# Will this change to a Trainium2 kernel pass its check?

The kernel runs 3 model parts in a row (w2v, aftf, olmo1) on the 8 cores of one Trainium2 chip. It is written with Tile and Bass and kept as a source tree under src/, which a build step joins into one file. The check builds it, runs it in the instruction-level simulator with the race detector on, and compares the outputs with a reference. The source before the change passes.

## The change

~~~diff
--- a/src/common/mlp.py
+++ b/src/common/mlp.py
@@ -44,7 +44,7 @@
             s.last(e, out, a.pair[3])
             banks.give(e.tick(copy(out[:, r0 : r0 + nr, T * (j % 4) : T * (j % 4) + T], ps.rearrange("p (s t) -> p s t", t=T))))
             yield
-def run(K, p, ups=(), downs=(), beside=None, loads=(), each=1):
+def run(K, p, ups=(), downs=(), beside=None, loads=(), every=1):
     a = K.A
     with section(K, f"mlp_{p.hid}_{len(ups)}{len(downs)}") as s:
         banks = Banks(K, s)
@@ -54,6 +54,6 @@
             for _ in steps:
                 if banks.i == 1:
                     K.stream.put(K, s, loads, (s.pe, 1))
-                for _ in range(each if beside else 0):
+                if beside and banks.i % every == 0:
                     beside.step()
 
--- a/src/olmo1/down.py
+++ b/src/olmo1/down.py
@@ -5,20 +5,25 @@
     nc.gpsimd.memset(f[:, :], 0.0)
     nc.gpsimd.affine_select(out=f[:, :], in_=f[:, :], pattern=[[-1, 224]], compare_op=ALU.not_equal, fill=1.0, base=96, channel_multiplier=1)
     nc.gpsimd.tensor_copy(b[:, :], f[:, :])
-def run(K, i):
+def run(K, q):
     nc, a = K.nc, K.A
-    sel, res, y, out = a["sel"], a["res3"], a[f"y3_{i}"], a.bank(4 + 2 * i)[:, 0:256]
-    with section(K, f"down_olmo1_{i}") as s:
-        for r in range(4):
-            nc.tensor.matmul(out, lhsT=sel[:, 96 - 32 * r : 224 - 32 * r], rhs=res[:, 4 * i + r, :], start=r == 0, stop=False)
-        for j in range(8):
-            hid, c = a[f"hid3_d{j // 2}"], 256 * (j % 2) + 128 * i
-            for r in range(8):
-                dn = a[f"dn{j // 4}{r // 4}"]
-                step = nc.tensor.matmul(out, lhsT=hid[:, r, c : c + 128], rhs=dn[:, r % 4, j % 4, :], start=False, stop=j == 7 and r == 7)
-                s.last(s.pe, hid, dn)
-        s.dve.wait(s.pe.tick(step))
-        s.dve.tick(nc.vector.tensor_copy(y[:, :], out))
-        s.last(s.pe, sel, res)
-        s.last(s.dve, y, a.pair[2 + i])
+    sel, res, hid = a["sel"], a["res3"], a[f"hid3_d{q}"]
+    with section(K, f"down_olmo1_{q}") as s:
+        for i in range(2):
+            out = a.bank(4 + 2 * i)[:, 0:256]
+            for r in range(4 if q == 0 else 0):
+                nc.tensor.matmul(out, lhsT=sel[:, 96 - 32 * r : 224 - 32 * r], rhs=res[:, 4 * i + r, :], start=r == 0, stop=False)
+                s.last(s.pe, sel, res)
+            for j in (2 * q, 2 * q + 1):
+                c = 256 * (j % 2) + 128 * i
+                for r in range(8):
+                    dn = a[f"dn{j // 4}{r // 4}"]
+                    step = nc.tensor.matmul(out, lhsT=hid[:, r, c : c + 128], rhs=dn[:, r % 4, j % 4, :], start=False, stop=j == 7 and r == 7)
+                    s.last(s.pe, hid, dn)
+            full = s.pe.tick(step)
+            if q == 3:
+                s.dve.wait(full)
+                s.free(s.dve.tick(nc.vector.tensor_copy(a[f"y3_{i}"][:, :], out)), a[f"y3_{i}"], a.pair[2 + i])
+            else:
+                s.free(full, a.pair[2 + i])
 
--- a/src/olmo1/fold.py
+++ b/src/olmo1/fold.py
@@ -1,3 +1,4 @@
+from src.common.section import section
 from src.common.types import ACTF, ALU
 class Fold:
     def __init__(self, K, c):
@@ -19,4 +20,9 @@
         s.last(s.act, high, g, t)
         s.last(s.dve, low, g, t)
         self.i += 1
+def steps(K, fold, n):
+    with section(K, f"fold{fold.c}{fold.i}") as s:
+        fold.into(s, None)
+        for _ in range(n):
+            fold.step()
 
--- a/src/olmo1/gateup.py
+++ b/src/olmo1/gateup.py
@@ -6,7 +6,7 @@
     half = q // 2
     with section(K, f"gateup{q}") as s:
         for j in range(2):
-            ps, sg = a.pair[(2 * q + j) % 4], a[f"sg{j}"]
+            ps, sg = a.pair[j], a[f"sg{j}"]
             for i, w in enumerate(("gate", "up")):
                 for c in range(8):
                     piece = a[f"{w}{half}0"]
@@ -21,7 +21,7 @@
                     ready = s.act.tick(nc.scalar.activation(out=sg[:, :], in_=ps[:, 0, 0:256], func=ACTF.Silu))
             s.dve.wait(full, ready)
             done = s.dve.tick(nc.vector.tensor_tensor(out=hid[:, j, :], in0=sg[:, :], in1=ps[:, 1, 0:256], op=ALU.mult))
-            s.free(done, a.pair[(2 * q + j) % 4], sg)
+            s.free(done, a.pair[j], sg)
         s.last(s.pe, z)
         s.last(s.dve, hid)
 
--- a/src/olmo1/plan.py
+++ b/src/olmo1/plan.py
@@ -1,12 +1,12 @@
 from src.common.types import BF16, F32
 KB = 1024
-AT = {"gate00": 0, "gate01": 8, "up00": 46, "up01": 54, "gate10": 86, "gate11": 94, "up10": 16, "up11": 114}
-SINCE = {"gate10": 10, "gate11": 12, "up10": 11, "up11": 13}
+AT = {"gate00": 0, "gate01": 8, "up00": 46, "up01": 54, "gate10": 86, "gate11": 8, "up10": 16, "up11": 54}
+SPAN = {"gate00": (2, 15), "up00": (2, 15), "gate01": (2, 8), "up01": (2, 8), "gate10": (10, 16), "up10": (11, 16), "gate11": (9, 15), "up11": (9, 15)}
 DOWN = {"dn00": (70, 13), "dn01": (78, 13), "dn10": (26, 15), "dn11": (156, 16)}
 PLAN = {
-    **{n: (o * KB, (128, 8, 512), BF16, SINCE.get(n, 2), 15 if o < 16 else 16) for n, o in AT.items()},
+    **{n: (o * KB, (128, 8, 512), BF16, *SPAN[n]) for n, o in AT.items()},
     **{n: (o * KB, (128, 4, 4, 256), BF16, since, 17) for n, (o, since) in DOWN.items()},
-    **{f"ft0{i}": ((16 + 2 * i) * KB, (128, 512), F32, 6, 6) for i in range(2)},
+    **{f"ft0{i}": ((16 + 2 * i) * KB, (128, 512), F32, 6, 8) for i in range(2)},
     **{f"ft1{i}": ((62 + 2 * i) * KB, (128, 512), F32, 12, 15) for i in range(2)},
     "z3_s": (67 * KB, (128, 8, 32), BF16, 15, 16),
     "z3_d": (135 * KB, (128, 8, 256), BF16, 11, 16),
--- a/src/schedule.py
+++ b/src/schedule.py
@@ -53,15 +53,15 @@
         project.norm(K, A)
         project.columns(K, A)
         gather(K, "hA_d", "hA_s")
-        load_(K, "olmo1_0", olmo1_load.gate_up(K, "gate00", "gate01", "up00", "up01"))
         attend.steps(K, both, 4)
         fold = olmo1_fold.Fold(K, 0)
-        mlp.run(K, A, range(4), beside=fold, each=2)
-        mlp.run(K, A, downs=range(4), beside=fold)
+        mlp.run(K, A, range(4), loads=olmo1_load.gate_up(K, "up00", "up01", "gate00", "gate01"))
+        mlp.run(K, A, downs=range(4), beside=fold, every=2)
         scatter(K, "pA_d0", "pA_s0")
-        mlp.run(K, A, downs=range(4, 8), beside=fold)
+        mlp.run(K, A, downs=range(4, 8), beside=fold, every=2)
         pA = scatter(K, "pA_d1", "pA_s1", later=True)
         attend.steps(K, both, 5)
+        olmo1_fold.steps(K, fold, 4)
         pA()
         scatter(K, "mixB_d", "mixB_s")
         aftf_load.cast(K)
@@ -75,10 +75,11 @@
         project.columns(K, B)
         x1()
         gather(K, "hB_d", "hB_s")
+        olmo1_fold.steps(K, fold, 8)
         warm.run(K, 40)
         mix.run(K, aftf_load.late(K))
         scatter(K, "mix2_d", "mix2_s")
-        mlp.run(K, B, (0, 1), loads=olmo1_load.gate_up(K, "up10"))
+        mlp.run(K, B, (0, 1), loads=olmo1_load.gate_up(K, "up10", "up11", "gate11"))
         project.matmuls(K, P)
         project.norm(K, P)
         mlp.run(K, B, (2,))
@@ -87,49 +88,51 @@
             gather(K, p.hd, p.h)
         stores.send_stripes(K, a["y0_root"], w2v.A.stripes, a["yA"])
         mlp.run(K, B, (3,), (0, 1))
+    fold = olmo1_fold.Fold(K, 1)
     with exchange.round_of(K, 5, "p2_0_d0", "p2_0_d1", "z3_d", "pB_d0", "pB_d1"):
-        mlp.run(K, C, range(4), range(4), loads=olmo1_load.gate_up(K, "gate10", "up11"))
+        mlp.run(K, C, range(4), range(4), beside=fold, every=2, loads=olmo1_load.gate_up(K, "gate10"))
         scatter(K, "p2_0_d0", "p2_0_s0")
-        mlp.run(K, C, downs=range(4, 8))
+        mlp.run(K, C, downs=range(4, 8), beside=fold, every=2)
         scatter(K, "p2_0_d1", "p2_0_s1")
-        mlp.run(K, B, downs=(2, 3, 4))
+        mlp.run(K, B, downs=(2, 3, 4), beside=fold, every=2)
         finish.run(K, C, ("stg2", 2))
         olmo1_enter.run(K, a["y2"])
-        mlp.run(K, B, downs=(5, 6))
+        mlp.run(K, B, downs=(5, 6), beside=fold, every=2)
         olmo1_enter.columns(K)
         z3 = gather(K, "z3_d", "z3_s", later=True)
-        mlp.run(K, B, downs=(7,))
-        fold = olmo1_fold.Fold(K, 1)
-        mlp.run(K, D, range(4), beside=fold, loads=olmo1_load.gate_up(K, "gate11"))
+        mlp.run(K, B, downs=(7,), beside=fold, loads=olmo1_load.down(K, "dn00", "dn01"))
+        mlp.run(K, D, range(4), beside=fold)
+        olmo1_fold.steps(K, fold, 8)
         z3()
         scatter(K, "pB_d0", "pB_s0")
         scatter(K, "pB_d1", "pB_s1")
-    with exchange.round_of(K, 5, "hid3_d0", "hid3_d1", "p2_1_d0", "p2_1_d1", "res3"):
-        gateup.quarter(K, 0, olmo1_load.down(K, "dn00", "dn01"))
-        gather(K, "hid3_d0", "hid3_s0")
-        gateup.quarter(K, 1)
-        gather(K, "hid3_d1", "hid3_s1")
-        mlp.run(K, D, downs=range(8), beside=fold, each=2)
+    with exchange.round_of(K, 3, "hid3_d0", "hid3_d1", "res3"):
+        scatter(K, "res3", "y2c")
+        down.selector(K)
+        for q in range(2):
+            gateup.quarter(K, q)
+            gather(K, f"hid3_d{q}", f"hid3_s{q}")
+    with exchange.round_of(K, 8, "hid3_d2", "hid3_d3", "p2_1_d0", "p2_1_d1", "y0_root", "y1_root", "y2_root0", "y2_root1"):
+        for q in range(2, 4):
+            gateup.quarter(K, q)
+            gather(K, f"hid3_d{q}", f"hid3_s{q}")
+        mlp.run(K, D, downs=range(8))
+        load_(K, "olmo1_late", olmo1_load.down(K, "dn10", "dn11"))
         scatter(K, "p2_1_d0", "p2_1_s0")
         scatter(K, "p2_1_d1", "p2_1_s1")
-        load_(K, "olmo1_late", olmo1_load.down(K, "dn10", "dn11"))
-        scatter(K, "res3", "y2c")
-        down.selector(K)
-    with exchange.round_of(K, 6, "hid3_d2", "hid3_d3", "y0_root", "y1_root", "y2_root0", "y2_root1"):
-        for q in (2, 3):
-            gateup.quarter(K, q)
-            gather(K, f"hid3_d{q}", f"hid3_s{q}")
         finish.run(K, B)
+        for q in range(4):
+            down.run(K, q)
+            if q == 2:
+                stores.send_stripes(K, a["y0_root"], w2v.B.stripes, a["yB"])
+        for i in range(2):
+            stores.send_columns(K, a[f"y2_root{i}"], a[f"y3_{i}"])
         finish.run(K, D)
-        stores.send_stripes(K, a["y0_root"], w2v.B.stripes, a["yB"])
         stores.send_stripes(K, a["y1_root"], ((0, 1), (256, 1)), a["y2"])
-        stores.store(K, 0, a["y0_root"])
-        stores.store(K, 1, a["y1_root"])
-        for i in range(2):
-            down.run(K, i)
-            stores.send_columns(K, a[f"y2_root{i}"], a[f"y3_{i}"])
+    stores.store(K, 0, a["y0_root"])
     for i in range(2):
         stores.store(K, 2, a[f"y2_root{i}"], 128 * i)
+    stores.store(K, 1, a["y1_root"])
 def gather(K, dst, src, later=False):
     return exchange.gather(K, K.A[dst][:, :, :], K.A[src][:, :, :], later)
 def scatter(K, dst, src, later=False):
~~~

## Review

The change moves folds, gate/up loads and rounds in src/schedule.py and changes offsets and lifetimes in src/olmo1/plan.py. In which order do the old lines 1 to 80 of src/schedule.py issue sections, exchange rounds and loads before the change?

~~~text
$ cat -n src/schedule.py | sed -n '1,80p'
1	from src.aftf import enter, mix, near
2	from src.aftf import groups as aftf_groups
3	from src.aftf import load as aftf_load
4	from src.aftf import plan as aftf_plan
5	from src.common import arena, consts, exchange, finish, mlp, project, stores, warm
6	from src.common.context import Kernel
7	from src.olmo1 import down, gateup
8	from src.olmo1 import enter as olmo1_enter
9	from src.olmo1 import fold as olmo1_fold
10	from src.olmo1 import load as olmo1_load
11	from src.olmo1 import plan as olmo1_plan
12	from src.w2v import attend, load, qkv
13	from src.w2v import enter as w2v_enter
14	from src.w2v import config as w2v
15	from src.w2v import plan as w2v_plan
16	from src.w2v.groups import GROUP
17	PLAN = {**consts.PLAN, **w2v_plan.PLAN, **aftf_plan.PLAN, **olmo1_plan.PLAN}
18	def run(tc, ins, outs):
19	    nc = tc.nc
20	    with nc.sbuf_tensor("arena", [128, arena.SIZE // 4], arena.F32) as slab:
21	        K = Kernel(tc, ins, outs, arena.Arena(nc, slab, PLAN))
22	        with tc.manual_schedule():
23	            stages(K)
24	def stages(K):
25	    a, load_ = K.A, K.stream.issue
26	    A, B, (C, D), P = GROUP["A"], GROUP["B"], aftf_groups.STRIPES, aftf_groups.PROJECT
27	    load_(K, "first", load.first(K))
28	    K.read_rank()
29	    load.norm_vectors(K)
30	    consts.make(K)
31	    load_(K, "heads", load.entered(K) + load.heads(K) + aftf_load.positions(K) + load.kept(K))
32	    load.other_vectors(K)
33	    with exchange.round_of(K, 6, "h0_1", "mixA_d", "mixB_d", "hA_d", "pA_d0", "pA_d1"):
34	        load.cast(K, 0, 16)
35	        w2v_enter.run(K)
36	        gather(K, "h0_1", "h0_s")
37	        load.biases(K)
38	        load.cast(K, 16, 39)
39	        near.weigh(K)
40	        qkv.run(K, 0)
41	        near.flip(K)
42	        load.residual(K)
43	        qkv.run(K, 1, load.second(K) + aftf_load.early(K))
44	        aftf_load.vectors(K)
45	        olmo1_load.vectors(K)
46	        aftf_load.biases(K)
47	        both = attend.Attend(K, (w2v.A, w2v.B))
48	        attend.steps(K, both, 12)
49	        scatter(K, "mixA_d", "mixA_s")
50	        olmo1_load.cast(K)
51	        attend.steps(K, both, 4)
52	        project.matmuls(K, A)
53	        project.norm(K, A)
54	        project.columns(K, A)
55	        gather(K, "hA_d", "hA_s")
56	        load_(K, "olmo1_0", olmo1_load.gate_up(K, "gate00", "gate01", "up00", "up01"))
57	        attend.steps(K, both, 4)
58	        fold = olmo1_fold.Fold(K, 0)
59	        mlp.run(K, A, range(4), beside=fold, each=2)
60	        mlp.run(K, A, downs=range(4), beside=fold)
61	        scatter(K, "pA_d0", "pA_s0")
62	        mlp.run(K, A, downs=range(4, 8), beside=fold)
63	        pA = scatter(K, "pA_d1", "pA_s1", later=True)
64	        attend.steps(K, both, 5)
65	        pA()
66	        scatter(K, "mixB_d", "mixB_s")
67	        aftf_load.cast(K)
68	    with exchange.round_of(K, 6, "x1_d", "hB_d", "mix2_d", "h2_d0", "h2_d1", "y0_root"):
69	        finish.run(K, A, ("stg2", 0))
70	        enter.run(K, a["yA"])
71	        project.matmuls(K, B)
72	        project.columns(K, aftf_groups.ENTER)
73	        x1 = gather(K, "x1_d", "x1_s", later=True)
74	        project.norm(K, B)
75	        project.columns(K, B)
76	        x1()
77	        gather(K, "hB_d", "hB_s")
78	        warm.run(K, 40)
79	        mix.run(K, aftf_load.late(K))
80	        scatter(K, "mix2_d", "mix2_s")
~~~

Lines 1 to 80 of src/schedule.py showed the first fold running beside group A of the MLP and loads issued through K.stream.issue. What do lines 80 to 136 of the same file issue after that, and how do gather and scatter call exchange?

~~~text
$ cat -n src/schedule.py | sed -n '80,136p'
80	        scatter(K, "mix2_d", "mix2_s")
81	        mlp.run(K, B, (0, 1), loads=olmo1_load.gate_up(K, "up10"))
82	        project.matmuls(K, P)
83	        project.norm(K, P)
84	        mlp.run(K, B, (2,))
85	        for p in (C, D):
86	            project.columns(K, p)
87	            gather(K, p.hd, p.h)
88	        stores.send_stripes(K, a["y0_root"], w2v.A.stripes, a["yA"])
89	        mlp.run(K, B, (3,), (0, 1))
90	    with exchange.round_of(K, 5, "p2_0_d0", "p2_0_d1", "z3_d", "pB_d0", "pB_d1"):
91	        mlp.run(K, C, range(4), range(4), loads=olmo1_load.gate_up(K, "gate10", "up11"))
92	        scatter(K, "p2_0_d0", "p2_0_s0")
93	        mlp.run(K, C, downs=range(4, 8))
94	        scatter(K, "p2_0_d1", "p2_0_s1")
95	        mlp.run(K, B, downs=(2, 3, 4))
96	        finish.run(K, C, ("stg2", 2))
97	        olmo1_enter.run(K, a["y2"])
98	        mlp.run(K, B, downs=(5, 6))
99	        olmo1_enter.columns(K)
100	        z3 = gather(K, "z3_d", "z3_s", later=True)
101	        mlp.run(K, B, downs=(7,))
102	        fold = olmo1_fold.Fold(K, 1)
103	        mlp.run(K, D, range(4), beside=fold, loads=olmo1_load.gate_up(K, "gate11"))
104	        z3()
105	        scatter(K, "pB_d0", "pB_s0")
106	        scatter(K, "pB_d1", "pB_s1")
107	    with exchange.round_of(K, 5, "hid3_d0", "hid3_d1", "p2_1_d0", "p2_1_d1", "res3"):
108	        gateup.quarter(K, 0, olmo1_load.down(K, "dn00", "dn01"))
109	        gather(K, "hid3_d0", "hid3_s0")
110	        gateup.quarter(K, 1)
111	        gather(K, "hid3_d1", "hid3_s1")
112	        mlp.run(K, D, downs=range(8), beside=fold, each=2)
113	        scatter(K, "p2_1_d0", "p2_1_s0")
114	        scatter(K, "p2_1_d1", "p2_1_s1")
115	        load_(K, "olmo1_late", olmo1_load.down(K, "dn10", "dn11"))
116	        scatter(K, "res3", "y2c")
117	        down.selector(K)
118	    with exchange.round_of(K, 6, "hid3_d2", "hid3_d3", "y0_root", "y1_root", "y2_root0", "y2_root1"):
119	        for q in (2, 3):
120	            gateup.quarter(K, q)
121	            gather(K, f"hid3_d{q}", f"hid3_s{q}")
122	        finish.run(K, B)
123	        finish.run(K, D)
124	        stores.send_stripes(K, a["y0_root"], w2v.B.stripes, a["yB"])
125	        stores.send_stripes(K, a["y1_root"], ((0, 1), (256, 1)), a["y2"])
126	        stores.store(K, 0, a["y0_root"])
127	        stores.store(K, 1, a["y1_root"])
128	        for i in range(2):
129	            down.run(K, i)
130	            stores.send_columns(K, a[f"y2_root{i}"], a[f"y3_{i}"])
131	    for i in range(2):
132	        stores.store(K, 2, a[f"y2_root{i}"], 128 * i)
133	def gather(K, dst, src, later=False):
134	    return exchange.gather(K, K.A[dst][:, :, :], K.A[src][:, :, :], later)
135	def scatter(K, dst, src, later=False):
136	    return exchange.scatter(K, K.A[dst][:, :, :], K.A[src][:, :, :], later)
~~~

How does src/common/section.py order a section against earlier ones, and what do last and free do?

~~~text
$ cat -n src/common/section.py | sed -n '1,40p'
1	from contextlib import contextmanager
2	ENGINES = ("tensor", "scalar", "vector", "gpsimd")
3	def whole(t):
4	    return t[tuple(slice(None) for _ in t.shape)]
5	class Clock:
6	    def __init__(self, section, engine, sem):
7	        self.section, self.engine, self.sem, self.n, self.seen = section, engine, sem, 0, {}
8	    def tick(self, step):
9	        step.then_inc(self.sem, 1)
10	        self.n += 1
11	        return self, self.n
12	    def wait(self, *marks):
13	        for clock, n in marks:
14	            if clock.section is self.section and self.seen.get(clock, 0) < n:
15	                self.seen[clock] = n
16	                self.engine.wait_ge(clock.sem, n)
17	class Section:
18	    def __init__(self, nc, sems, done):
19	        self.done, self.at_end, self.loads = done, {}, {}
20	        self.sp = Clock(self, nc.sync, None)
21	        self.clocks = [Clock(self, getattr(nc, e), sem) for e, sem in zip(ENGINES, sems)]
22	        self.pe, self.act, self.dve, self.pool = self.clocks
23	    def free(self, mark, *tensors):
24	        self.done.setdefault((mark[0].sem, mark[1]), []).extend(map(whole, tensors))
25	    def last(self, clock, *tensors):
26	        for t in tensors:
27	            self.at_end[clock, t.name] = t
28	    def close(self):
29	        for (clock, _), t in self.at_end.items():
30	            self.free((clock, clock.n), t)
31	        for c in self.clocks:
32	            if c.n:
33	                self.done.setdefault((c.sem, c.n), [])
34	@contextmanager
35	def section(K, name):
36	    done = {}
37	    with K.nc.named_scope(name), K.tc.tile_critical(name=name, done=done):
38	        s = Section(K.nc, K.sems, done)
39	        yield s
40	        s.close()
~~~

src/common/section.py showed that each section is a tile_critical with a done table, that free hands tensors to one exact count and that wait skips marks of other sections. What do PLAN offsets and lifetimes mean in src/common/arena.py?

~~~text
$ cat -n src/common/arena.py | sed -n '1,28p'
1	from src.common.types import BF16, F32
2	SIZE = 207 * 1024
3	PAIRS = 4
4	def width(shape, dtype):
5	    n = 4 if dtype == F32 else 2
6	    for d in shape[1:]:
7	        n *= d
8	    return n
9	def check(plan):
10	    rows = [(o, o + width(s, t), a, b, n) for n, (o, s, t, a, b) in plan.items()]
11	    for i, (lo, hi, a, b, n) in enumerate(rows):
12	        assert hi <= SIZE and lo % 32 == 0, f"{n} ends at {hi}"
13	        for lo2, hi2, a2, b2, n2 in rows[:i]:
14	            assert hi <= lo2 or hi2 <= lo or b < a2 or b2 < a, f"{n} and {n2} share bytes in stages {max(a, a2)}..{min(b, b2)}"
15	class Arena:
16	    def __init__(self, nc, slab, plan):
17	        check(plan)
18	        base = nc.lookup_mloc(slab).addr
19	        self.t = {n: nc.alloc_sbuf_tensor_at(n, list(s), t, offset=base + o) for n, (o, s, t, _, _) in plan.items()}
20	        for name, shape in (("y0_root", [1280, 1024]), ("y1_root", [512, 1024]), ("y2_root0", [128, 2048]), ("y2_root1", [128, 2048])):
21	            self.t[name] = nc.dram_tensor(name, shape, BF16)
22	        self.pair = [nc.alloc_psum_tensor(f"pair{i}", [128, 2, 512], F32) for i in range(PAIRS)]
23	    def __getitem__(self, name):
24	        return self.t[name]
25	    def bank(self, i):
26	        return self.pair[i // 2][:, i % 2, :]
27	    def half(self, i):
28	        return self.pair[i // 2][:, i % 2, :].bitcast(BF16)
~~~

src/common/arena.py showed that check asserts the size, the alignment and, for each pair, that byte ranges or stage ranges do not meet, while real tensors are fixed at offsets. What does src/olmo1/plan.py place, at which offsets and steps?

~~~text
$ cat -n src/olmo1/plan.py | sed -n '1,24p'
1	from src.common.types import BF16, F32
2	KB = 1024
3	AT = {"gate00": 0, "gate01": 8, "up00": 46, "up01": 54, "gate10": 86, "gate11": 94, "up10": 16, "up11": 114}
4	SINCE = {"gate10": 10, "gate11": 12, "up10": 11, "up11": 13}
5	DOWN = {"dn00": (70, 13), "dn01": (78, 13), "dn10": (26, 15), "dn11": (156, 16)}
6	PLAN = {
7	    **{n: (o * KB, (128, 8, 512), BF16, SINCE.get(n, 2), 15 if o < 16 else 16) for n, o in AT.items()},
8	    **{n: (o * KB, (128, 4, 4, 256), BF16, since, 17) for n, (o, since) in DOWN.items()},
9	    **{f"ft0{i}": ((16 + 2 * i) * KB, (128, 512), F32, 6, 6) for i in range(2)},
10	    **{f"ft1{i}": ((62 + 2 * i) * KB, (128, 512), F32, 12, 15) for i in range(2)},
11	    "z3_s": (67 * KB, (128, 8, 32), BF16, 15, 16),
12	    "z3_d": (135 * KB, (128, 8, 256), BF16, 11, 16),
13	    "sel": (44 * KB, (32, 224), BF16, 14, 17),
14	    "sel_f": (45 * KB, (32, 224), F32, 14, 14),
15	    "y2c": (102 * KB, (32, 8, 256), BF16, 15, 16),
16	    "res3": (122 * KB, (32, 8, 256), BF16, 15, 17),
17	    **{f"hid3_s{q}": ((62 + q) * KB, (128, 2, 256), BF16, 16, 17) for q in range(4)},
18	    **{f"hid3_d{q}": ((127, 165, 0, 8)[q] * KB, (128, 8, 512), BF16, 16, 17) for q in range(4)},
19	    "sg0": (193 * KB, (128, 256), F32, 16, 16),
20	    "sg1": (194 * KB, (128, 256), F32, 16, 16),
21	    **{f"y3_{i}": (66 * KB + 512 * i, (128, 256), BF16, 17, 17) for i in range(2)},
22	    "vec3": (197 * KB + 320, (128, 16), F32, 0, 15),
23	    "vec3_b": (197 * KB + 384, (128, 16), BF16, 0, 5),
24	}
~~~

How does the fold in src/olmo1/fold.py read, write and count its pieces?

~~~text
$ cat -n src/olmo1/fold.py | sed -n '1,21p'
1	from src.common.types import ACTF, ALU
2	class Fold:
3	    def __init__(self, K, c):
4	        self.K, self.c, self.i, self.added = K, c, 0, []
5	        self.todo = [(w, k) for w in ("up", "gate") for k in range(8)]
6	    def into(self, s, _):
7	        self.s, self.added = s, []
8	    def step(self):
9	        if self.i == len(self.todo):
10	            return
11	        (w, k), a, s = self.todo[self.i], self.K.A, self.s
12	        low, high, g, t = a[f"{w}{self.c}0"], a[f"{w}{self.c}1"], a["vec3"], a[f"ft{self.c}{self.i % 2}"]
13	        nc = self.K.nc
14	        s.act.wait(*self.added[-2:-1])
15	        done = s.act.tick(nc.scalar.activation(out=t[:, :], in_=high[:, k, :], func=ACTF.Copy, scale=g[:, 8 + k : 9 + k]))
16	        s.dve.wait(done)
17	        step = nc.vector.scalar_tensor_tensor(out=low[:, k, :], in0=low[:, k, :], scalar=g[:, k : k + 1], in1=t[:, :], op0=ALU.mult, op1=ALU.add)
18	        self.added.append(s.dve.tick(step))
19	        s.last(s.act, high, g, t)
20	        s.last(s.dve, low, g, t)
21	        self.i += 1
~~~

How does mlp.run in src/common/mlp.py drive the fold and the loads beside its banks?

~~~text
$ cat -n src/common/mlp.py | sed -n '1,58p'
1	from src.common.section import section
2	from src.common.types import ACTF
3	def chunks(T):
4	    n = 8 if 8 * T <= 512 else 4
5	    return [(r, n) for r in range(0, 8, n)]
6	class Banks:
7	    def __init__(self, K, s):
8	        self.K, self.s, self.i, self.emptied = K, s, 0, []
9	    def take(self, n):
10	        self.s.pe.wait(*self.emptied[-2:-1] if self.i > 1 else ())
11	        self.i += 1
12	        return self.K.A.bank(6 + (self.i - 1) % 2)[:, 0:n]
13	    def give(self, mark):
14	        self.emptied.append(mark)
15	        return mark
16	def up(K, s, p, banks, tiles):
17	    nc, a, T = K.nc, K.A, p.T
18	    h, w, hid = a[p.hd], a[p.wup], a[p.hid]
19	    for j in tiles:
20	        for r0, nr in chunks(T):
21	            ps = banks.take(nr * T)
22	            for k in range(8):
23	                cols = h[:, r0 : r0 + nr, T * k : T * k + T]
24	                mm = nc.tensor.matmul(ps, lhsT=w[:, k, 128 * j : 128 * j + 128], rhs=cols, start=k == 0, stop=k == 7)
25	            s.act.wait(s.pe.tick(mm))
26	            b, out = a[p.vec][:, p.bup + j : p.bup + j + 1], hid[:, j, r0 * T : r0 * T + nr * T]
27	            s.last(s.pe, h, w)
28	            s.last(s.act, hid, a[p.vec], a.pair[3])
29	            banks.give(s.act.tick(nc.scalar.activation(out=out, in_=ps, func=ACTF.Gelu_apprx_tanh, bias=b)))
30	            yield
31	def down(K, s, p, banks, tiles):
32	    nc, a, T = K.nc, K.A, p.T
33	    w, hid = a[p.wdn], a[p.hid]
34	    s.pe.wait(*banks.emptied[-1:])
35	    for j in tiles:
36	        for r0, nr in chunks(T):
37	            ps = banks.take(nr * T)
38	            for k in range(4):
39	                mm = nc.tensor.matmul(ps, lhsT=w[:, k, 128 * j : 128 * j + 128], rhs=hid[:, k, r0 * T : r0 * T + nr * T], start=k == 0, stop=k == 3)
40	            e, copy = ((s.dve, nc.vector.tensor_copy), (s.act, nc.scalar.copy))[banks.i % 2]
41	            e.wait(s.pe.tick(mm))
42	            out = a[f"{p.ps}{j // 4}"]
43	            s.last(s.pe, w, hid)
44	            s.last(e, out, a.pair[3])
45	            banks.give(e.tick(copy(out[:, r0 : r0 + nr, T * (j % 4) : T * (j % 4) + T], ps.rearrange("p (s t) -> p s t", t=T))))
46	            yield
47	def run(K, p, ups=(), downs=(), beside=None, loads=(), each=1):
48	    a = K.A
49	    with section(K, f"mlp_{p.hid}_{len(ups)}{len(downs)}") as s:
50	        banks = Banks(K, s)
51	        if beside:
52	            beside.into(s, (4,))
53	        for steps in (up(K, s, p, banks, ups), down(K, s, p, banks, downs)):
54	            for _ in steps:
55	                if banks.i == 1:
56	                    K.stream.put(K, s, loads, (s.pe, 1))
57	                for _ in range(each if beside else 0):
58	                    beside.step()
~~~

src/common/mlp.py showed that loads share a section with the fold. How does src/common/exchange.py count and wait for gathers and scatters in a round?

~~~text
$ cat -n src/common/exchange.py | sed -n '1,40p'
1	from contextlib import contextmanager
2	from concourse import mybir
3	from concourse.replica_groups import get_cc_xor_peer_info
4	from src.common.section import whole
5	from src.common.types import CORES, GROUPS
6	@contextmanager
7	def round_of(K, transfers, *filled):
8	    outs = [whole(K.A[n]) for n in filled]
9	    with K.tc.collective(replica_groups=GROUPS, shared_outs=outs, sems=transfers) as cc:
10	        K.round = (cc, iter(cc.sems))
11	        yield
12	        assert next(K.round[1], None) is None, "the round has transfers left"
13	def send(K, dst, src, later, **how):
14	    cc, sems = K.round
15	    arrived = next(sems)
16	    with K.nc.named_scope("send_" + src.tensor.name):
17	        inc = cc.remote_dma_broadcast_einops(dst, src, remote_sem=arrived, **how)
18	        if later:
19	            return lambda: cc.wait_inc(arrived, inc, acquire=[dst], block_collective=True)
20	        cc.wait_inc(arrived, inc, acquire=[dst])
21	def gather(K, dst, src, later=False):
22	    flat = src if len(src.shape) == 2 else src.rearrange("p k t -> p (k t)")
23	    return send(K, dst, flat, later, repeat="R p c -> S p R c")
24	def scatter(K, dst, src, later=False):
25	    return send(K, dst, src, later, rearrange="R p S c -> S p R c")
26	def to_root(K, dst, parts):
27	    cc, sems = K.round
28	    arrived = next(sems)
29	    for place, src in parts(0):
30	        K.nc.gpsimd.dma_start(out=place, in_=src)
31	    for arm in K.tc.SwitchCoreId([mybir.EngineType.Pool], n=128):
32	        rank = arm.logical % CORES
33	        if rank:
34	            peer = get_cc_xor_peer_info(arm.logical, rank)
35	            for place, src in parts(rank):
36	                cc.remote_dma(place, src, remote_sem=arrived, pid=peer.peer_pid, routing_id=peer.peer_routing_id, dma_engine_mask=peer.peer_dma_mask)
37	        else:
38	            masks = [get_cc_xor_peer_info(arm.logical + r, r).peer_dma_mask for r in range(1, CORES)]
39	            cc.wait_entry_barrier(synchronizes=[whole(dst)])
40	            cc.wait_inc(arrived, len(parts(0)) * sum(m.bit_count() for m in masks), acquire=[whole(dst)])
~~~

Which tiles and banks does src/olmo1/gateup.py read and free per quarter?

~~~text
$ cat -n src/olmo1/gateup.py | sed -n '1,26p'
1	from src.common.section import section
2	from src.common.types import ACTF, ALU
3	def quarter(K, q, loads=()):
4	    nc, a = K.nc, K.A
5	    z, hid = a["z3_d"], a[f"hid3_s{q}"]
6	    half = q // 2
7	    with section(K, f"gateup{q}") as s:
8	        for j in range(2):
9	            ps, sg = a.pair[(2 * q + j) % 4], a[f"sg{j}"]
10	            for i, w in enumerate(("gate", "up")):
11	                for c in range(8):
12	                    piece = a[f"{w}{half}0"]
13	                    lhsT = piece[:, c, :].rearrange("p (m j) -> p m j", j=4)[:, :, 2 * (q % 2) + j]
14	                    s.last(s.pe, piece)
15	                    step = nc.tensor.matmul(ps[:, i, 0:256], lhsT=lhsT, rhs=z[:, :, 32 * c : 32 * c + 32], start=c == 0, stop=c == 7)
16	                full = s.pe.tick(step)
17	                if s.pe.n == 1:
18	                    K.stream.put(K, s, loads, full)
19	                if i == 0:
20	                    s.act.wait(full)
21	                    ready = s.act.tick(nc.scalar.activation(out=sg[:, :], in_=ps[:, 0, 0:256], func=ACTF.Silu))
22	            s.dve.wait(full, ready)
23	            done = s.dve.tick(nc.vector.tensor_tensor(out=hid[:, j, :], in0=sg[:, :], in1=ps[:, 1, 0:256], op=ALU.mult))
24	            s.free(done, a.pair[(2 * q + j) % 4], sg)
25	        s.last(s.pe, z)
26	        s.last(s.dve, hid)
~~~

src/common/exchange.py showed that rounds go through tc.collective, and src/common/section.py that sections go through tc.tile_critical. Which pages and lines of docs/ speak of tile_critical, collective and manual_schedule?

~~~text
$ grep -rnE 'tile_critical|collective\(|manual_schedule|shared_outs|done=' docs
(library or docs, not printed)
~~~

The grep over docs/ pointed to docs/trainium-docs/programming-models/02-tile.md lines 118 to 176 on critical sections. What do lines 112 to 188 say about done?

~~~text
$ cat -n docs/trainium-docs/programming-models/02-tile.md | sed -n '112,188p'
(library or docs, not printed)
~~~

The docs lines said that Tile reads done at close. Which T, banks and names does src/aftf/groups.py give to the stripes C and D?

~~~text
$ cat -n src/aftf/groups.py | sed -n '1,10p'
1	from types import SimpleNamespace
2	from src.aftf.config import BA, BM, BUP, EPS, GA, GM, MINE
3	ENTER = SimpleNamespace(T=MINE, at=0, z="zg2", h="x1_s", vec="vec2", gain=GA, bias=BA, banks=(4, 5))
4	PROJECT = SimpleNamespace(T=MINE, mix="mix2_d", w="wo2", x="xC", z="zg2", scratch="stg2", row=1, eps=EPS, after="bd2")
5	def stripe(h):
6	    return SimpleNamespace(
7	        T=32, at=32 * h, z="zg2", h=f"h2_s{h}", vec="vec2", gain=GM, bias=BM, banks=((4, 5), (0, 2))[h], hd=f"h2_d{h}", wup="wup2", hid=f"hid2_{h}", bup=BUP,
8	        wdn="wdn2", ps=f"p2_{h}_s", pd=f"p2_{h}_d", x="xC", y="y2",
9	    )
10	STRIPES = (stripe(0), stripe(1))
~~~

By src/common/mlp.py with T 32 for C and D, fold 1 gets 4, 2, 3, 2, 2 and 3 steps, likely leaving a last fold section empty. One point stays open: the empty fold section. Does the changed kernel pass?

## Verdict

1. The change spreads fold 0 and fold 1 over more sections, puts up11 and gate11 on the bytes of up01 and gate01, splits down.run into four sections and makes rounds of 3 and 8.
2. Shared bytes: the stage ranges of gate01/up01 (2-8) do not meet those of gate11/up11 (9-15), nor does that of ft0 (16 KB, 6-8) meet that of up10 (16 KB, from 11). Program order agrees: fold 0 takes 2+2+4+8=16 steps before gate11 loads. 02-tile.md line 154 says that, for sections with done=, Tile orders at their edges the uses of two differently named alloc_sbuf_tensor_at placements that have bytes in common.
3. Load inside a fold section: gate10 loads in the C section, where banks.i 2, 4, 6, 8 gives four steps, all on up10/up11 (fold.py line 5). No race.
4. PSUM: gateup keeps pair[0] and pair[1], down keeps banks 4 and 6 from q 0 to q 3. mlp.py line 12 uses pair[3] before that.
5. Rounds: 3 and 4+4 transfers match. hid3_d2 and hid3_d3 replace gate00 and gate11, whose readers stand before that round.
6. Steps 4+2+3+2+2+3=16 leave the last fold 1 section empty, with done empty. This stays open; likely harmless. Result: passes.

Forecast: passes.

## The check

~~~text
tile_stack_w2v_aftf_olmo1.py: 37 modules, 1210 lines
Relative error of output 0 in the simulator: 3.564e-03
Relative error of output 1 in the simulator: 4.761e-03
Relative error of output 2 in the simulator: 5.763e-03
1 passed
~~~

## What the pass rests on

The kernel passed, so the empty fold section and the round of 8 did no harm. Safety likely rests most on fold 0 finishing before up11 and gate11 reuse the bytes at 54 and 8 KB. Which lines of the changed src/schedule.py place the last eight steps of fold 0 before the load in the B section?

~~~text
$ cat -n src/schedule.py | sed -n '53,92p'
53	        project.norm(K, A)
54	        project.columns(K, A)
55	        gather(K, "hA_d", "hA_s")
56	        attend.steps(K, both, 4)
57	        fold = olmo1_fold.Fold(K, 0)
58	        mlp.run(K, A, range(4), loads=olmo1_load.gate_up(K, "up00", "up01", "gate00", "gate01"))
59	        mlp.run(K, A, downs=range(4), beside=fold, every=2)
60	        scatter(K, "pA_d0", "pA_s0")
61	        mlp.run(K, A, downs=range(4, 8), beside=fold, every=2)
62	        pA = scatter(K, "pA_d1", "pA_s1", later=True)
63	        attend.steps(K, both, 5)
64	        olmo1_fold.steps(K, fold, 4)
65	        pA()
66	        scatter(K, "mixB_d", "mixB_s")
67	        aftf_load.cast(K)
68	    with exchange.round_of(K, 6, "x1_d", "hB_d", "mix2_d", "h2_d0", "h2_d1", "y0_root"):
69	        finish.run(K, A, ("stg2", 0))
70	        enter.run(K, a["yA"])
71	        project.matmuls(K, B)
72	        project.columns(K, aftf_groups.ENTER)
73	        x1 = gather(K, "x1_d", "x1_s", later=True)
74	        project.norm(K, B)
75	        project.columns(K, B)
76	        x1()
77	        gather(K, "hB_d", "hB_s")
78	        olmo1_fold.steps(K, fold, 8)
79	        warm.run(K, 40)
80	        mix.run(K, aftf_load.late(K))
81	        scatter(K, "mix2_d", "mix2_s")
82	        mlp.run(K, B, (0, 1), loads=olmo1_load.gate_up(K, "up10", "up11", "gate11"))
83	        project.matmuls(K, P)
84	        project.norm(K, P)
85	        mlp.run(K, B, (2,))
86	        for p in (C, D):
87	            project.columns(K, p)
88	            gather(K, p.hd, p.h)
89	        stores.send_stripes(K, a["y0_root"], w2v.A.stripes, a["yA"])
90	        mlp.run(K, B, (3,), (0, 1))
91	    fold = olmo1_fold.Fold(K, 1)
92	    with exchange.round_of(K, 5, "p2_0_d0", "p2_0_d1", "z3_d", "pB_d0", "pB_d1"):
~~~

Line 78 of the changed src/schedule.py runs the last eight steps of fold 0, and line 82 loads gate11 onto the bytes of gate01 at 8 KB. With line 78 moved behind line 82, does the check report the read of gate01 as one of bytes that another tensor wrote last?

The change gives gate11 the bytes of gate01 at 8 KB, and its stage ranges only compare numbers. What keeps gate01 intact for the gate half of fold 0 is the program order: line 78 reads it before line 82 loads gate11. By 02-tile.md line 154, Tile orders the uses of these two differently named placements at the edges of sections with done=. With the fold behind the load, the Copy activation of fold.py should wait for the load and then read bytes of gate11 through gate01, a bad read and not a race. The build's plan check should not notice.

~~~diff
--- a/src/schedule.py
+++ b/src/schedule.py
@@ -75,11 +75,11 @@
         project.columns(K, B)
         x1()
         gather(K, "hB_d", "hB_s")
-        olmo1_fold.steps(K, fold, 8)
         warm.run(K, 40)
         mix.run(K, aftf_load.late(K))
         scatter(K, "mix2_d", "mix2_s")
         mlp.run(K, B, (0, 1), loads=olmo1_load.gate_up(K, "up10", "up11", "gate11"))
+        olmo1_fold.steps(K, fold, 8)
         project.matmuls(K, P)
         project.norm(K, P)
         mlp.run(K, B, (2,))
~~~

Bad read: the kernel should build, then the simulator should stop at the Copy activation in src/olmo1/fold.py that reads gate01, with a message that its bytes are potentially conflicting with gate11. No race detector name should appear.

~~~text
tile_stack_w2v_aftf_olmo1.py: 37 modules, 1210 lines
E   concourse.bass_interp.WorkerFailure: Worker process crashed during simulation: 1 (exit code 1), 3 (exit code 1), 4 (exit code 1), 5 (exit code 1), 7 (exit code 1), 8 (exit code 1)
E   Worker 1 raised RuntimeError: Attempt to read data for sbuf tensor timed_kernel/gate01_202 (id: 115) accessed memory that's potentially conflicting with
E     - timed_kernel/gate11_206 (debug: Some(OpDebugInfo(OpDebugInfoData { op_name: None, tensorizer_id: None, filename: Some("tile_stack_w2v_aftf_olmo1.py"), lineno: Some(396), bass_funcname: Some("common_arena__Arena.__init__"), kernel_name: Some("test_tile_stack_w2v_aftf_olmo1:timed_kernel"), 
E    [len(self.mem_ids) = 149]
E   caused by RuntimeError: in instruction I-1767: OpDebugInfo(OpDebugInfoData { op_name: None, tensorizer_id: None, filename: Some("tile_stack_w2v_aftf_olmo1.py"), lineno: Some(722), bass_funcname: Some("olmo1_fold__Fold.step"), kernel_name: Some("test_tile_stack_w2v_aftf_olmo1:timed_kernel/fold08"), 
E   (The other workers' errors are in this exception's `raised`, and on stderr.)
1 failed
~~~

## Why

In src/olmo1/plan.py the change gives gate11 the 8 KB offset of gate01. In the version that passed, src/schedule.py runs the last eight steps of fold 0, which read gate01, at line 78, before line 82 loads gate11. Moving that section behind the load made the check fail: worker 1, in section fold08, read gate01 on memory potentially conflicting with gate11. That message bears out the order for gate01 alone; the runs do not isolate ft0 and up10, up01 and up11, the four sections of down.run, the regrouped rounds or the empty fold 1 section. In these runs, fold 0 held where all its steps stood before the B section that loads up10, and failed where its gate01 reads stood behind the gate11 load in that section.

Read before the verdict: src/schedule.py:1-80, src/schedule.py:80-136, src/common/section.py:1-40, src/common/arena.py:1-28, src/olmo1/plan.py:1-24, src/olmo1/fold.py:1-21, src/common/mlp.py:1-58, src/common/exchange.py:1-40, src/olmo1/gateup.py:1-26, docs/trainium-docs/programming-models/02-tile.md:112-188, src/aftf/groups.py:1-10.
